# Will this change to a Trainium2 kernel pass its check?

The kernel runs 3 model parts in a row (amd135, samvit, qwen05) on the 8 cores of one Trainium2 chip. It is written with Tile and Bass and kept as a source tree under src/, which a build step joins into one file. The check builds it, runs it in the instruction-level simulator with the race detector on, and compares the outputs with a reference. The source before the change passes.

## The change

~~~diff
--- a/src/amd135/mlp.py
+++ b/src/amd135/mlp.py
@@ -21,6 +21,8 @@
     if j >= 2:
         pe.wait_ge(s.hid, 4 * r + j - 1)
         pe.wait_ge(s.hx, 16 * r + 16)
+    elif j == 1:
+        pe.wait_ge(s.x, 2 * r + 1)
     for side, place in enumerate((gate, up)):
         for c in range(6):
             n, at = place(r, c)
@@ -30,7 +32,7 @@
                 if c == 0:
                     pe.wait_ge(s.ld[n % 10], 32 * (n // 10 + 1))
             rows = (t.hT, t.hB)[j // 2][:, c]
-            last = pe.matmul(t.bank(2 * (j % 2) + side), rows, row(k, n, at + 512 * (j % 2), 512), start=c == 0, stop=c == 5)
+            last = pe.matmul(t.bank(2 - 2 * (j % 2) + side), rows, row(k, n, at + 512 * (j % 2), 512), start=c == 0, stop=c == 5)
         last.then_inc(s.gu, 1)
 def turn(k, r, j):
     t, s = k.t, k.s
@@ -46,7 +48,7 @@
         n, at = down(r, c)
         if side == 1 and c == 0:
             pe.wait_ge(s.ld[n % 10], 32 * (n // 10 + 1))
-        last = wide(pe, t.pair(2 * side), t.hidT[:, 8 * side + c], row(k, n, at, 768), c == 0, c == 7)
+        last = wide(pe, t.pair(1 + side), t.hidT[:, 8 * side + c], row(k, n, at, 768), c == 0, c == 7)
     if c1 == 8:
         last.then_inc(s.dn, 1)
 def act(k, r):
@@ -62,7 +64,7 @@
             if j == 2:
                 a.wait_ge(s.rx, 16 * r + 16)
             over = (t.stat[:, 1:2], t.rB[:])[j // 2]
-            a.activation(t.sg[:, j % 2], t.bank(2 * (j % 2)), ACT.Silu, scale=over).then_inc(s.sg, 1)
+            a.activation(t.sg[:, j % 2], t.bank(2 - 2 * (j % 2)), ACT.Silu, scale=over).then_inc(s.sg, 1)
         if j:
             a.wait_ge(s.th, 4 * r + j)
             dst = t.hidT[:, 4 * j - 4 : 4 * j].rearrange("p c n -> p (c n)")
@@ -75,6 +77,6 @@
         v.wait_ge(s.sg, 4 * r + j + 1)
         if 4 * r + j >= 2:
             v.wait_ge(s.th, 4 * r + j - 1)
-        up_, over = t.bank(2 * (j % 2) + 1), (t.stat[:, 1:2], t.rB[:])[j // 2]
+        up_, over = t.bank(3 - 2 * (j % 2)), (t.stat[:, 1:2], t.rB[:])[j // 2]
         v.scalar_tensor_tensor(t.hid[:, j % 2, 0:512], up_, over, t.sg[:, j % 2], ALU.mult, ALU.mult).then_inc(s.hid, 1)
 
--- a/src/amd135/qkv.py
+++ b/src/amd135/qkv.py
@@ -10,6 +10,8 @@
     for i, (first, pair) in enumerate(((WQ, 2), (WV, 1))):
         n, _ = narrow(r, first)
         pe.wait_ge(s.ld[n % 10], 32 * (n // 10 + 1))
+        if i:
+            pe.wait_ge(s.x, 2 * r)
         for c in range(6):
             last = wide(pe, t.pair(pair), t.hT[:, c], row(k, *narrow(r, first + c), 768), c == 0, c == 5)
             if i == 0 and c in (1, 4):
--- a/src/common/halves.py
+++ b/src/common/halves.py
@@ -15,14 +15,15 @@
     k.act.copy(t.po[:], t.pair(2)[:, 0:768]).then_inc(s.po, 1)
     k.pool.wait_ge(s.po, i + 1)
     sends.to_neighbour(k, [(t.pr[:], t.po[:], s.px, 16)], s.lpx)
-def residual(k, i, ready, more):
+def rows16(k, i):
     t, s, v = k.t, k.s, k.dve
     v.wait_ge(s.px, 16 * i + 16)
     v.tensor_tensor(t.x[:], t.x[:], t.pr[:], ALU.add).then_inc(s.xr, 1)
     v.wait_ge(s.dn, 2 * i + 2)
     v.wait_ge(s.xr, i + 1)
-    v.tensor_tensor(t.xb[:], t.x[:], t.pair(0)[:, 0:768], ALU.add).then_inc(s.xb, 1)
-    if more:
-        v.wait_ge(s.xb, ready)
-        v.tensor_tensor(t.x[:], t.x[:], t.pair(0)[:, 0:768], ALU.add).then_inc(s.x, 1)
+    v.tensor_tensor(t.xb[:], t.x[:], t.pair(1)[:, 0:768], ALU.add).then_inc(s.xb, 1)
+def residual(k, ready):
+    t, s = k.t, k.s
+    k.dve.wait_ge(s.xb, ready)
+    k.dve.tensor_tensor(t.x[:], t.x[:], t.pair(1)[:, 0:768], ALU.add).then_inc(s.x, 1)
 
--- a/src/common/out.py
+++ b/src/common/out.py
@@ -26,11 +26,13 @@
         last = wide(k.pe, t.pair(0), t.mixT[:, c], row(k, *place(c), 768), c == 0 and bias is None, c == 5)
     if part:
         last.then_inc(s.o, 1)
+def rows16(k, r):
+    t, s = k.t, k.s
+    k.dve.wait_ge(s.o, r + 1)
+    k.dve.tensor_tensor(t.xb[:], t.x[:], t.pair(0)[:, 0:768], ALU.add).then_inc(s.xb, 1)
 def residual(k, r, ready=0):
     t, s = k.t, k.s
     k.dve.wait_ge(s.o, r + 1)
-    if ready:
-        k.dve.tensor_tensor(t.xb[:], t.x[:], t.pair(0)[:, 0:768], ALU.add).then_inc(s.xb, 1)
-        k.dve.wait_ge(s.xb, ready)
+    k.dve.wait_ge(s.xb, ready)
     k.dve.tensor_tensor(t.x[:], t.x[:], t.pair(0)[:, 0:768], ALU.add).then_inc(s.x, 1)
 
--- a/src/samvit/mlp.py
+++ b/src/samvit/mlp.py
@@ -25,12 +25,12 @@
         pe.wait_ge(s.hx, 48)
     elif j == 0:
         pe.wait_ge(s.ht, 2 * NORM + 4)
-    wide(pe, t.pair(j % 2), bias(k, B_UP + j % 2), t.brow, True, False)
+    wide(pe, t.pair(1 - j % 2), bias(k, B_UP + j % 2), t.brow, True, False)
     for c in range(6):
         n, at = up(c, j % 2)
         if j == 0 and c % 4 == 0:
             pe.wait_ge(s.ld[n % 10], 32 * (n // 10 + 1))
-        last = wide(pe, t.pair(j % 2), (t.hT, t.hB)[j // 2][:, c], row(k, n, at, 768), False, c == 5)
+        last = wide(pe, t.pair(1 - j % 2), (t.hT, t.hB)[j // 2][:, c], row(k, n, at, 768), False, c == 5)
     last.then_inc(s.gu, 1)
 def turn(k, j):
     t, s = k.t, k.s
@@ -40,7 +40,7 @@
     flips(k.pe, t.bank16(6 + j % 2), t.hid[:, j % 2], 0, 6, t.eye[:, 0], 6).then_inc(s.th, 1)
 def product(k, side, c0, c1):
     t, s, pe = k.t, k.s, k.pe
-    pair = t.pair(2 * side)
+    pair = t.pair(1 + side)
     if side == 0 and c0 == 0:
         wide(pe, pair, bias(k, B_DOWN), t.brow, True, False)
     if side == 1:
@@ -59,7 +59,7 @@
         a.wait_ge(s.gu, GU0 + j + 1)
         if j >= 2:
             a.wait_ge(s.th, HID0 + j - 1)
-        a.activation(t.hid[:, j % 2], t.pair(j % 2)[:, 0:768], ACT.Gelu_apprx_tanh).then_inc(s.hid, 1)
+        a.activation(t.hid[:, j % 2], t.pair(1 - j % 2)[:, 0:768], ACT.Gelu_apprx_tanh).then_inc(s.hid, 1)
     a.preload_act_table_set(EXP_LOG)
 def dve(k):
     t, s, v = k.t, k.s, k.dve
--- a/src/schedule.py
+++ b/src/schedule.py
@@ -41,6 +41,8 @@
                 pe.warm(k, 5, 18)
                 k.act.preload_act_table_set(norm.EXP_LOG)
             norm.rms(k, 2 * r, consts.gain(k, 6 * r))
+            if r:
+                halves.residual(k, 2 * r)
             if r == 0:
                 consts.build_turns(k)
             qkv.products(k, r)
@@ -57,15 +59,16 @@
             out.turn(k, r, 1)
             out.turned(k, r, 1)
             out.product(k, r, 1, weight)
-            out.residual(k, r, 2 * r + 1)
+            out.rows16(k, r)
             gather.release(k, r)
             norm.rms(k, 2 * r + 1, consts.gain(k, 12 + 6 * r))
+            out.residual(k, r, 2 * r + 1)
             halves.swap_rows(k, r, True)
             if r == 1:
                 consts.build_later(k)
             mlp.emit(k, r)
             halves.send_part(k, r)
-            halves.residual(k, r, 2 * r + 2, r < LAYERS - 1)
+            halves.rows16(k, r)
         finish.hand_over(k, 2 * LAYERS)
         for sem, n in ((s.lk, 48 * LAYERS), (s.lv, 64 * LAYERS), (s.crl, 16 * LAYERS)):
             k.pool.wait_ge(sem, n)
@@ -95,7 +98,7 @@
         halves.swap_rows(k, sam_config.ROUND, False)
         sam_mlp.emit(k)
         halves.send_part(k, sam_config.ROUND)
-        halves.residual(k, sam_config.ROUND, 7, False)
+        halves.rows16(k, sam_config.ROUND)
         sam_finish.hand_over(k)
         k.sp.wait_ge(s.y0a, 32)
         for sem, n in ((s.lpk, 16), (s.lpv, 16), (s.ly0, 4), (s.ly1, 4), (s.lhx, 80), (s.lpx, 48)):
~~~

## Review

The change moves PSUM pairs in the MLP files, delays the 32-bit residual behind the norm, and adds waits on s.x. The question here is what order src/schedule.py gives to norm, products, output, residual and exchange.

~~~text
$ cat -n src/schedule.py | sed -n '1,80p'
1	from src import feed
2	from src.amd135 import attend, finish, gather, mlp, plan, qkv
3	from src.amd135.config import LAYERS
4	from src.common import consts, halves, norm, out, pe
5	from src.common.kinds import BF, CORES, P
6	from src.qwen05 import begin, cache
7	from src.qwen05 import config as q_config
8	from src.qwen05 import finish as q_finish
9	from src.qwen05 import mix as q_mix
10	from src.qwen05 import mlp as q_mlp
11	from src.qwen05 import norm as q_norm
12	from src.qwen05 import out as q_out
13	from src.qwen05 import qkv as q_qkv
14	from src.qwen05 import scores as q_scores
15	from src.samvit import attend as sam_attend
16	from src.samvit import config as sam_config
17	from src.samvit import finish as sam_finish
18	from src.samvit import mlp as sam_mlp
19	from src.samvit import plan as sam_plan
20	from src.samvit import qkv as sam_qkv
21	from src.samvit import swap
22	AMD135 = """knock ring kg vg kt eye mask maskw vecs cs csr x xb hT ra rb kr qr kT vA qT mE mL mT pT rs4 mix mixT sg hid hidT stat
23	xs brow hank turn mnew tabT vrow gains hank32 cs2 tq tabB kn hB rB pr po"""
24	SAMVIT = "knock ring eye vecs brow hank x xb hT kT vA qT mE mT pT rs4 mix mixT hid hidT stat lnst xs kp vp kn kpos xq hB pr po"
25	QWEN05 = """ring eye vecs turn ones ones32 mnew stat kpos xq pgh pgx yq qx qa qs qm qh qk qc qg qn vt ma mb mc nm d28 qw qwn rq qo mx
26	ph px pt pgt sq hq yp yb yo"""
27	def first_meeting(k):
28	    t, nc = k.t, k.nc
29	    nc.gpsimd.memset(t.knock[:], 0.0)
30	    with k.tc.collective(replica_groups=[list(range(CORES))], shared_outs=[t.knocks[:]], sems=1) as cc:
31	        inc = cc.remote_dma_broadcast_einops(t.knocks[:], t.knock[:], remote_sem=cc.sems[0], repeat="R p f -> S p R f")
32	        cc.wait_inc(cc.sems[0], inc, acquire=[t.knocks[:]], block_collective=True)
33	def amd135(k):
34	    s = k.s
35	    shared = [d[:, :, :] for d in (*k.keys_all[0].values(), *k.keys_all[1].values(), *k.values_all[0], *k.values_all[1])]
36	    tensors = k.used(AMD135) + shared
37	    with k.tc.tile_critical(done=k.ended(tensors, (s.ep, s.ea, s.ev, s.eg, s.es))):
38	        feed.early(k)
39	        for r in range(LAYERS):
40	            if r == 0:
41	                pe.warm(k, 5, 18)
42	                k.act.preload_act_table_set(norm.EXP_LOG)
43	            norm.rms(k, 2 * r, consts.gain(k, 6 * r))
44	            if r == 0:
45	                consts.build_turns(k)
46	            qkv.products(k, r)
47	            qkv.turns(k, r)
48	            qkv.leave(k, r)
49	            if r == 0:
50	                consts.build_masks(k)
51	            gather.keys_and_values(k, r)
52	            if r == 0:
53	                consts.spread_bias(k)
54	            attend.emit(k, r)
55	            weight = lambda c, r=r: plan.narrow(r, plan.WO + c)
56	            out.product(k, r, 0, weight)
57	            out.turn(k, r, 1)
58	            out.turned(k, r, 1)
59	            out.product(k, r, 1, weight)
60	            out.residual(k, r, 2 * r + 1)
61	            gather.release(k, r)
62	            norm.rms(k, 2 * r + 1, consts.gain(k, 12 + 6 * r))
63	            halves.swap_rows(k, r, True)
64	            if r == 1:
65	                consts.build_later(k)
66	            mlp.emit(k, r)
67	            halves.send_part(k, r)
68	            halves.residual(k, r, 2 * r + 2, r < LAYERS - 1)
69	        finish.hand_over(k, 2 * LAYERS)
70	        for sem, n in ((s.lk, 48 * LAYERS), (s.lv, 64 * LAYERS), (s.crl, 16 * LAYERS)):
71	            k.pool.wait_ge(sem, n)
72	        k.pool.wait_ge(s.lxa, 16)
73	        k.close((s.dn, 4), (s.po, 2), (s.xb, 4))
74	def samvit(k):
75	    s = k.s
76	    tensors = k.used(SAMVIT) + [k.y0_all[:, :, :], k.y1_all[:, :, :]]
77	    with k.tc.tile_critical(done=k.ended(tensors, (s.ep, s.ea, s.ev, s.eg, s.es))):
78	        feed.late(k)
79	        k.pe.wait_ge(s.xb, 4)
80	        norm.layer(k, sam_config.NORM, 0, (s.xa, 16), k.t.xs, sam_config.G_A, sam_config.B_A)
~~~

The order in amd135 is norm, products, turns, attention, out, norm, swap_rows, mlp, send_part, residual; feed.late and samvit follow. The question is how samvit and qwen05 go on.

~~~text
$ cat -n src/schedule.py | sed -n '74,150p'
74	def samvit(k):
75	    s = k.s
76	    tensors = k.used(SAMVIT) + [k.y0_all[:, :, :], k.y1_all[:, :, :]]
77	    with k.tc.tile_critical(done=k.ended(tensors, (s.ep, s.ea, s.ev, s.eg, s.es))):
78	        feed.late(k)
79	        k.pe.wait_ge(s.xb, 4)
80	        norm.layer(k, sam_config.NORM, 0, (s.xa, 16), k.t.xs, sam_config.G_A, sam_config.B_A)
81	        sam_finish.begin(k)
82	        sam_qkv.products(k)
83	        sam_qkv.leave(k)
84	        swap.keys_and_values(k)
85	        swap.send_input(k)
86	        cache.turn(k)
87	        sam_attend.emit(k)
88	        weight = lambda i: sam_plan.narrow(sam_plan.WO + i)
89	        out.product(k, sam_config.ROUND, 0, weight, (sam_qkv.bias(k, sam_config.B_O), k.t.brow))
90	        out.turn(k, sam_config.ROUND, 1)
91	        out.turned(k, sam_config.ROUND, 1)
92	        out.product(k, sam_config.ROUND, 1, weight)
93	        out.residual(k, sam_config.ROUND)
94	        norm.layer(k, sam_config.NORM + 1, 1, (s.x, sam_config.X0 + 1), k.t.x, sam_config.G_M, sam_config.B_M)
95	        halves.swap_rows(k, sam_config.ROUND, False)
96	        sam_mlp.emit(k)
97	        halves.send_part(k, sam_config.ROUND)
98	        halves.residual(k, sam_config.ROUND, 7, False)
99	        sam_finish.hand_over(k)
100	        k.sp.wait_ge(s.y0a, 32)
101	        for sem, n in ((s.lpk, 16), (s.lpv, 16), (s.ly0, 4), (s.ly1, 4), (s.lhx, 80), (s.lpx, 48)):
102	            k.pool.wait_ge(sem, n)
103	        k.close((s.dn, 6), (s.po, 3), (s.xb, 7))
104	def qwen05(k):
105	    t, s = k.t, k.s
106	    tensors = k.used(QWEN05)
107	    with k.tc.tile_critical(done=k.ended(tensors, (s.ep, s.ea, s.ev, s.eg, s.es))):
108	        begin.emit(k)
109	        q_norm.emit(k, t.qx[:], q_config.G_A, t.qh[:], 1, 1, 0, 6)
110	        q_finish.clear(k)
111	        q_qkv.products(k)
112	        q_qkv.turns(k)
113	        q_scores.products(k)
114	        q_scores.maxima(k)
115	        q_scores.weights(k)
116	        q_mix.products(k)
117	        q_mix.leave(k)
118	        q_out.product(k)
119	        q_norm.emit(k, t.px[:], q_config.G_M, t.ph[:], 10, 20, 3, 7)
120	        q_out.gather(k)
121	        q_mlp.products(k)
122	        q_mlp.gates(k)
123	        q_mlp.down(k)
124	        q_finish.emit(k)
125	        for sem, n in ((s.lpg, 32), (s.ly2, 8)):
126	            k.pool.wait_ge(sem, n)
127	        for arm in k.pool.switch_core_id(n=128):
128	            if arm.logical % 8 == 0:
129	                k.pool.wait_ge(s.lhq, 8)
130	        k.close((s.qp, 16), (s.qa, 5), (s.qd, 33))
131	def run(k):
132	    nc = k.nc
133	    k.y1_all = nc.dram_tensor("y1_all", [P, CORES, 768], BF)
134	    k.y0_all = nc.dram_tensor("y0_all", [P, CORES, 768], BF)
135	    gather.buffers(k)
136	    first_meeting(k)
137	    consts.load(k)
138	    consts.build(k)
139	    amd135(k)
140	    samvit(k)
141	    first = k.me < 1
142	    with k.tc.tile_critical(done={(k.s.sy, 1): [k.y1_all[:, :, :]]}):
143	        k.sp.wait_ge(k.s.y1a, 32)
144	        k.sp.wait_ge(k.s.pga, 16)
145	        k.sp.clobber_nop([k.sp.lower_ap(k.y1_all[:, :, :])])
146	        k.sp.sem_inc(k.s.sy, 1)
147	    for out_, rows in ((k.outs[0], k.y0_all), (k.outs[1], k.y1_all)):
148	        dst = out_[:, :].rearrange("(r p) f -> p r f", r=CORES)
149	        nc.sync.dma_start(dst, rows[:, :, :], cond=first, bounds_check="skip_entire_dma")
150	    qwen05(k)
~~~

The question is which banks and semaphores the unchanged amd135 MLP uses on PE, ACT and DVE.

~~~text
$ cat -n src/amd135/mlp.py | sed -n '1,80p'
1	from src.amd135.plan import down, gate, up
2	from src.common.kinds import ACT, ALU
3	from src.common.norm import EXP_LOG
4	from src.common.pe import flips, wide
5	from src.common.stream import row
6	UNITS = 4
7	def emit(k, r):
8	    for j in range(UNITS):
9	        gate_up(k, r, j)
10	        if j:
11	            turn(k, r, j - 1)
12	    product(k, r, 1, 0, 4)
13	    turn(k, r, UNITS - 1)
14	    product(k, r, 0, 0, 3)
15	    product(k, r, 1, 4, 8)
16	    product(k, r, 0, 3, 8)
17	    act(k, r)
18	    dve(k, r)
19	def gate_up(k, r, j):
20	    t, s, pe = k.t, k.s, k.pe
21	    if j >= 2:
22	        pe.wait_ge(s.hid, 4 * r + j - 1)
23	        pe.wait_ge(s.hx, 16 * r + 16)
24	    for side, place in enumerate((gate, up)):
25	        for c in range(6):
26	            n, at = place(r, c)
27	            if j == 0:
28	                if side == 0 and c % 3 == 0:
29	                    pe.wait_ge(s.ht, 4 * r + 3 + c // 3)
30	                if c == 0:
31	                    pe.wait_ge(s.ld[n % 10], 32 * (n // 10 + 1))
32	            rows = (t.hT, t.hB)[j // 2][:, c]
33	            last = pe.matmul(t.bank(2 * (j % 2) + side), rows, row(k, n, at + 512 * (j % 2), 512), start=c == 0, stop=c == 5)
34	        last.then_inc(s.gu, 1)
35	def turn(k, r, j):
36	    t, s = k.t, k.s
37	    k.pe.wait_ge(s.hid, 4 * r + j + 1)
38	    if j >= 2:
39	        k.pe.wait_ge(s.hT2, 4 * r + j - 1)
40	    flips(k.pe, t.bank16(6 + j % 2), t.hid[:, j % 2], 0, 4, t.eye[:, 0], 4).then_inc(s.th, 1)
41	def product(k, r, side, c0, c1):
42	    t, s, pe = k.t, k.s, k.pe
43	    if side == 1:
44	        pe.wait_ge(s.hT2, 4 * r + 3 + c0 // 4)
45	    for c in range(c0, c1):
46	        n, at = down(r, c)
47	        if side == 1 and c == 0:
48	            pe.wait_ge(s.ld[n % 10], 32 * (n // 10 + 1))
49	        last = wide(pe, t.pair(2 * side), t.hidT[:, 8 * side + c], row(k, n, at, 768), c == 0, c == 7)
50	    if c1 == 8:
51	        last.then_inc(s.dn, 1)
52	def act(k, r):
53	    t, s, a = k.t, k.s, k.act
54	    a.preload_act_table(ACT.Silu)
55	    a.wait_ge(s.rs, 2 * r + 2)
56	    a.wait_ge(s.hk, 8)
57	    for j in range(UNITS + 1):
58	        if j < UNITS:
59	            a.wait_ge(s.gu, 8 * r + 2 * j + 1)
60	            if 4 * r + j >= 2:
61	                a.wait_ge(s.hid, 4 * r + j - 1)
62	            if j == 2:
63	                a.wait_ge(s.rx, 16 * r + 16)
64	            over = (t.stat[:, 1:2], t.rB[:])[j // 2]
65	            a.activation(t.sg[:, j % 2], t.bank(2 * (j % 2)), ACT.Silu, scale=over).then_inc(s.sg, 1)
66	        if j:
67	            a.wait_ge(s.th, 4 * r + j)
68	            dst = t.hidT[:, 4 * j - 4 : 4 * j].rearrange("p c n -> p (c n)")
69	            a.copy(dst, t.bank16(6 + (j - 1) % 2)[:, 0:512]).then_inc(s.hT2, 1)
70	    a.preload_act_table_set(EXP_LOG)
71	def dve(k, r):
72	    t, s, v = k.t, k.s, k.dve
73	    for j in range(UNITS):
74	        v.wait_ge(s.gu, 8 * r + 2 * j + 2)
75	        v.wait_ge(s.sg, 4 * r + j + 1)
76	        if 4 * r + j >= 2:
77	            v.wait_ge(s.th, 4 * r + j - 1)
78	        up_, over = t.bank(2 * (j % 2) + 1), (t.stat[:, 1:2], t.rB[:])[j // 2]
79	        v.scalar_tensor_tensor(t.hid[:, j % 2, 0:512], up_, over, t.sg[:, j % 2], ALU.mult, ALU.mult).then_inc(s.hid, 1)
~~~

The question is what swap_rows, send_part and residual of the halves file read, write and wait on.

~~~text
$ cat -n src/common/halves.py | sed -n '1,40p'
1	from src.common import sends
2	from src.common.kinds import ALU
3	def swap_rows(k, i, rms):
4	    t, s = k.t, k.s
5	    flat = lambda ap: ap[:].rearrange("p c n -> p (c n)")
6	    jobs = [(flat(t.hB), flat(t.hT), s.hx, 16)]
7	    if rms:
8	        k.pool.wait_ge(s.rs, 2 * i + 2)
9	        jobs.append((t.rB[:], t.stat[:, 1:2], s.rx, 16))
10	    k.pool.wait_ge(s.ht, 4 * i + 4)
11	    sends.to_neighbour(k, jobs, s.lhx)
12	def send_part(k, i):
13	    t, s = k.t, k.s
14	    k.act.wait_ge(s.dn, 2 * i + 1)
15	    k.act.copy(t.po[:], t.pair(2)[:, 0:768]).then_inc(s.po, 1)
16	    k.pool.wait_ge(s.po, i + 1)
17	    sends.to_neighbour(k, [(t.pr[:], t.po[:], s.px, 16)], s.lpx)
18	def residual(k, i, ready, more):
19	    t, s, v = k.t, k.s, k.dve
20	    v.wait_ge(s.px, 16 * i + 16)
21	    v.tensor_tensor(t.x[:], t.x[:], t.pr[:], ALU.add).then_inc(s.xr, 1)
22	    v.wait_ge(s.dn, 2 * i + 2)
23	    v.wait_ge(s.xr, i + 1)
24	    v.tensor_tensor(t.xb[:], t.x[:], t.pair(0)[:, 0:768], ALU.add).then_inc(s.xb, 1)
25	    if more:
26	        v.wait_ge(s.xb, ready)
27	        v.tensor_tensor(t.x[:], t.x[:], t.pair(0)[:, 0:768], ALU.add).then_inc(s.x, 1)
~~~

The question is what the output projection reads, writes and waits on.

~~~text
$ cat -n src/common/out.py | sed -n '1,45p'
1	from src.common.kinds import ALU
2	from src.common.pe import flips, wide
3	from src.common.stream import row
4	def turn(k, r, part):
5	    t, s = k.t, k.s
6	    k.pe.wait_ge(s.mi, 3 * r + 2 + part)
7	    if part:
8	        k.pe.wait_ge(s.tm, 4 * r + 2)
9	    first, count = ((0, 4), (4, 2))[part]
10	    flips(k.pe, t.bank16(2), t.mix, first, count, t.eye[:, 0]).then_inc(s.tm, 1)
11	def turned(k, r, part):
12	    t, s = k.t, k.s
13	    k.dve.wait_ge(s.tm, 4 * r + 2 * part + 1)
14	    first, count = ((0, 4), (4, 2))[part]
15	    dst = t.mixT[:, first : first + count].rearrange("p c n -> p (c n)")
16	    k.dve.tensor_copy(dst, t.bank16(2)[:, 0 : 128 * count]).then_inc(s.tm, 1)
17	def product(k, r, part, place, bias=None):
18	    t, s = k.t, k.s
19	    n, _ = place(0)
20	    k.pe.wait_ge(s.ld[n % 10], 32 * (n // 10 + 1))
21	    k.pe.wait_ge(s.tm, 4 * r + 2 * part + 2)
22	    first, count = ((0, 4), (4, 2))[part]
23	    for c in range(first, first + count):
24	        if c == 0 and bias is not None:
25	            wide(k.pe, t.pair(0), *bias, True, False)
26	        last = wide(k.pe, t.pair(0), t.mixT[:, c], row(k, *place(c), 768), c == 0 and bias is None, c == 5)
27	    if part:
28	        last.then_inc(s.o, 1)
29	def residual(k, r, ready=0):
30	    t, s = k.t, k.s
31	    k.dve.wait_ge(s.o, r + 1)
32	    if ready:
33	        k.dve.tensor_tensor(t.xb[:], t.x[:], t.pair(0)[:, 0:768], ALU.add).then_inc(s.xb, 1)
34	        k.dve.wait_ge(s.xb, ready)
35	    k.dve.tensor_tensor(t.x[:], t.x[:], t.pair(0)[:, 0:768], ALU.add).then_inc(s.x, 1)
~~~

The question is what the norm reads from x or xb, which banks it uses and on which engines.

~~~text
$ cat -n src/common/norm.py | sed -n '1,80p'
1	from src.common.kinds import ACT, ALU
2	from src.common.pe import flips, warm
3	EXP_LOG = "natural_log_exp_and_others"
4	def rms(k, n, gains):
5	    t, s = k.t, k.s
6	    k.act.wait_ge(s.xb, n)
7	    if n and n % 2 == 0:
8	        k.act.wait_ge(s.lpx, 8 * n)
9	    k.act.activation(t.ra[:], t.xb[:], ACT.Square, scale=768.0**-0.5, accum_out=t.stat[:, 0:1]).then_inc(s.ss, 1)
10	    k.act.wait_ge(s.ss, n + 1)
11	    root(k, n, t.stat[:, 0:1], t.stat[:, 1:2]).then_inc(s.rs, 1)
12	    turn(k, n, n)
13	    for half in range(2):
14	        k.dve.wait_ge(s.tp, 2 * n + half + 1)
15	        src = t.bank16(6 + half)[:, 0:384].rearrange("p (c n) -> p c n", c=3)
16	        k.dve.tensor_tensor(t.hT[:, 3 * half : 3 * half + 3], src, gains(3 * half, 3 * half + 3), ALU.mult).then_inc(s.ht, 1)
17	def root(k, n, mean, over, scale=1.0):
18	    t, s, a = k.t, k.s, k.act
19	    a.activation(over, mean, ACT.Ln, bias=t.stat[:, 3:4], scale=scale).then_inc(s.st3, 1)
20	    a.wait_ge(s.st3, n + 1)
21	    return a.activation(over, over, ACT.Exp, scale=-0.5)
22	def turn(k, n, ready):
23	    t, s = k.t, k.s
24	    if n:
25	        warm(k, 3, 5)
26	    k.pe.wait_ge(s.xb, ready)
27	    for half in range(2):
28	        flips(k.pe, t.bank16(6 + half), t.xb, 3 * half, 3, t.eye[:, 0], 6).then_inc(s.tp, 1)
29	    if n:
30	        warm(k, 3, 2)
31	def layer(k, n, i, need, rows, gain, bias):
32	    t, s, v = k.t, k.s, k.dve
33	    v.wait_ge(*need)
34	    st = t.lnst
35	    for half in range(2):
36	        last = v.bn_stats(st[:, 6 * half : 6 * half + 6], rows[:, 384 * half : 384 * half + 384])
37	    last.then_inc(s.bn, 1)
38	    v.wait_ge(s.bn, 2 * i + 1)
39	    v.bn_aggr(st[:, 12:14], st[:, 0:12]).then_inc(s.bn, 1)
40	    k.act.wait_ge(s.bn, 2 * i + 2)
41	    root(k, n, st[:, 13:14], st[:, 15:16]).then_inc(s.rs, 1)
42	    v.wait_ge(s.rs, n + 1)
43	    v.tensor_scalar(t.xb[:], rows[:], st[:, 12:13], st[:, 15:16], ALU.subtract, ALU.mult).then_inc(s.xb, 1)
44	    turn(k, n, n + 1)
45	    for c in range(6):
46	        if c % 3 == 0:
47	            v.wait_ge(s.tp, 2 * n + c // 3 + 1)
48	        src = t.bank16(6 + c // 3)[:, 128 * (c % 3) :][:, 0:128]
49	        g, b = t.vecs[:, gain + c : gain + c + 1], t.vecs[:, bias + c : bias + c + 1]
50	        last = v.tensor_scalar(t.hT[:, c], src, g, b, ALU.mult, ALU.add)
51	        if c % 3 == 2:
52	            last.then_inc(s.ht, 1)
~~~

The printed lines show the amd135 MLP's gate and up products in banks 0 to 3, its down product in pairs 0 and 2, and its transposes in bank16 6 and 7. Hazards so far: pair 0 against the late x add, s.x counts. The question is where s.x, s.xb, s.xr and X0 are incremented or waited on.

~~~text
$ grep -rnE 's\.(x|xb|xr)\b|X0\b|"x"' src
src/samvit/config.py:7:X0 = 4
src/samvit/finish.py:5:    k.dve.tensor_copy(t.x[:], t.xs[:]).then_inc(s.x, 1)
src/samvit/finish.py:8:    k.pool.wait_ge(s.xb, 7)
src/schedule.py:73:        k.close((s.dn, 4), (s.po, 2), (s.xb, 4))
src/schedule.py:79:        k.pe.wait_ge(s.xb, 4)
src/schedule.py:94:        norm.layer(k, sam_config.NORM + 1, 1, (s.x, sam_config.X0 + 1), k.t.x, sam_config.G_M, sam_config.B_M)
src/schedule.py:103:        k.close((s.dn, 6), (s.po, 3), (s.xb, 7))
src/common/norm.py:6:    k.act.wait_ge(s.xb, n)
src/common/norm.py:26:    k.pe.wait_ge(s.xb, ready)
src/common/norm.py:43:    v.tensor_scalar(t.xb[:], rows[:], st[:, 12:13], st[:, 15:16], ALU.subtract, ALU.mult).then_inc(s.xb, 1)
src/common/halves.py:21:    v.tensor_tensor(t.x[:], t.x[:], t.pr[:], ALU.add).then_inc(s.xr, 1)
src/common/halves.py:23:    v.wait_ge(s.xr, i + 1)
src/common/halves.py:24:    v.tensor_tensor(t.xb[:], t.x[:], t.pair(0)[:, 0:768], ALU.add).then_inc(s.xb, 1)
src/common/halves.py:26:        v.wait_ge(s.xb, ready)
src/common/halves.py:27:        v.tensor_tensor(t.x[:], t.x[:], t.pair(0)[:, 0:768], ALU.add).then_inc(s.x, 1)
src/common/arena.py:25:    ("x", [768], F32, None),
src/common/out.py:33:        k.dve.tensor_tensor(t.xb[:], t.x[:], t.pair(0)[:, 0:768], ALU.add).then_inc(s.xb, 1)
src/common/out.py:34:        k.dve.wait_ge(s.xb, ready)
src/common/out.py:35:    k.dve.tensor_tensor(t.x[:], t.x[:], t.pair(0)[:, 0:768], ALU.add).then_inc(s.x, 1)
src/amd135/finish.py:5:    k.pool.wait_ge(s.xb, value)
~~~

PE helpers wide, warm and flips occur in the changed paths. The question is which bank warm writes and what width wide covers.

~~~text
$ cat -n src/common/pe.py | sed -n '1,60p'
1	from src.common.kinds import P
2	def wide(pe, dst, lhsT, rhs, start, stop):
3	    pe.matmul(dst[:, 0:512], lhsT, rhs[:, 0:512], start=start, stop=stop)
4	    return pe.matmul(dst[:, 512:768], lhsT, rhs[:, 512:768], start=start, stop=stop)
5	def flips(pe, bank16, src, first, count, eye, step=None):
6	    last = None
7	    for i in range(count):
8	        c = first + i
9	        cols = src[:, 128 * c : 128 * c + 128] if step is None else src[:, c : c + 127 * step + 1 : step]
10	        last = pe.transpose(bank16[:, 128 * i : 128 * i + 128], cols, eye)
11	    return last
12	def warm(k, bank, count):
13	    zero = k.t.knock[:, 0:1]
14	    for _ in range(count):
15	        k.pe.matmul(k.t.bank(bank), zero.broadcast_to([P, P]), zero.broadcast_to([P, 512]), start=True, stop=True)
16	def add(pe, out, lhsT, rhs, start=False, stop=False):
17	    return pe.matmul(out, lhsT, rhs, start=start, stop=stop, skip_group_check=True)
~~~

pe.py line 15 shows warm writes a whole bank, and norm.py line 25 calls it for bank 3 whenever n is not zero, ahead of its wait. The question is where common/ defines bank and pair.

~~~text
$ grep -rnE 'bank|pair\b|def clear|def close' src/common
src/common/sends.py:8:def to_pair(k, dst, src, arrived, left):
src/common/norm.py:15:        src = t.bank16(6 + half)[:, 0:384].rearrange("p (c n) -> p c n", c=3)
src/common/norm.py:28:        flips(k.pe, t.bank16(6 + half), t.xb, 3 * half, 3, t.eye[:, 0], 6).then_inc(s.tp, 1)
src/common/norm.py:48:        src = t.bank16(6 + c // 3)[:, 128 * (c % 3) :][:, 0:128]
src/common/halves.py:15:    k.act.copy(t.po[:], t.pair(2)[:, 0:768]).then_inc(s.po, 1)
src/common/halves.py:24:    v.tensor_tensor(t.xb[:], t.x[:], t.pair(0)[:, 0:768], ALU.add).then_inc(s.xb, 1)
src/common/halves.py:27:        v.tensor_tensor(t.x[:], t.x[:], t.pair(0)[:, 0:768], ALU.add).then_inc(s.x, 1)
src/common/ctx.py:14:    def close(self, pe, act, dve):
src/common/arena.py:118:        self.pairs = [nc.alloc_psum_tensor(f"pair{i}", [P, 1024], F32) for i in range(BANKS // 2)]
src/common/arena.py:119:    def bank(self, i):
src/common/arena.py:121:    def bank16(self, i):
src/common/arena.py:122:        return self.bank(i).bitcast(BF)
src/common/arena.py:123:    def pair(self, i):
src/common/consts.py:108:    columns = t.bank16(6)[:, 0:NROWS]
src/common/pe.py:5:def flips(pe, bank16, src, first, count, eye, step=None):
src/common/pe.py:10:        last = pe.transpose(bank16[:, 128 * i : 128 * i + 128], cols, eye)
src/common/pe.py:12:def warm(k, bank, count):
src/common/pe.py:15:        k.pe.matmul(k.t.bank(bank), zero.broadcast_to([P, P]), zero.broadcast_to([P, 512]), start=True, stop=True)
src/common/softmax.py:8:    return k.t.bank(n % RING)
src/common/softmax.py:11:    src = k.t.bank(n % RING).rearrange("p (h c) -> p h c", h=per)
src/common/softmax.py:16:def flip_maxima(k, bank, g, n):
src/common/softmax.py:20:        last = add(k.pe, bank[0:66, at : at + width], k.t.mE[:, g], eye[:, 0:width], start=at == 0, stop=True)
src/common/softmax.py:32:    src = t.pair(2 + m % 2)[:].rearrange("p (a n) -> p a n", a=2)[:, :, 0 : 4 * n].rearrange("p a (h n) -> p a h n", n=n)
src/common/softmax.py:38:    return k.t.pair(2 + m % 2)
src/common/softmax.py:42:    src = t.bank(3)[:, 0:260].rearrange("p (h e) -> p h e", e=65)
src/common/out.py:10:    flips(k.pe, t.bank16(2), t.mix, first, count, t.eye[:, 0]).then_inc(s.tm, 1)
src/common/out.py:16:    k.dve.tensor_copy(dst, t.bank16(2)[:, 0 : 128 * count]).then_inc(s.tm, 1)
src/common/out.py:25:            wide(k.pe, t.pair(0), *bias, True, False)
src/common/out.py:26:        last = wide(k.pe, t.pair(0), t.mixT[:, c], row(k, *place(c), 768), c == 0 and bias is None, c == 5)
src/common/out.py:33:        k.dve.tensor_tensor(t.xb[:], t.x[:], t.pair(0)[:, 0:768], ALU.add).then_inc(s.xb, 1)
src/common/out.py:35:    k.dve.tensor_tensor(t.x[:], t.x[:], t.pair(0)[:, 0:768], ALU.add).then_inc(s.x, 1)
~~~

norm.py lines 25 and 30 call warm on bank 3, which the new halves residual would read as part of pair 1 if pairs are adjacent banks. The question is whether arena.py maps bank 3 into pair 1.

~~~text
$ cat -n src/common/arena.py | sed -n '108,128p'
108	                at[name] = top
109	                top += -(-n // 64) * 64
110	            else:
111	                host, _, more = place[1:].partition("+")
112	                at[name] = at[host] + int(more or 0)
113	        base = -(-nc.sbuf_base // 64) * 64
114	        self.slab = nc.alloc_sbuf_tensor("arena", [P, top + base - nc.sbuf_base], mybir.dt.uint8)
115	        self.names = [row[0] for row in ROWS]
116	        for name, shape, kind, _ in ROWS:
117	            setattr(self, name, nc.alloc_sbuf_tensor_at(name, [P, *shape], kind, offset=base + at[name]))
118	        self.pairs = [nc.alloc_psum_tensor(f"pair{i}", [P, 1024], F32) for i in range(BANKS // 2)]
119	    def bank(self, i):
120	        return self.pairs[i // 2][:, 512 * (i % 2) : 512 * (i % 2) + 512]
121	    def bank16(self, i):
122	        return self.bank(i).bitcast(BF)
123	    def pair(self, i):
124	        return self.pairs[i]
~~~

Reordered DVE work and the new s.x wait could block; the question is which lines of src/ wait on s.dn, s.px or s.o, and the value of LAYERS.

~~~text
$ grep -rnE 's\.(dn|px|o)\b|LAYERS =|LAYERS,' src
src/samvit/mlp.py:54:        last.then_inc(s.dn, 1)
src/samvit/plan.py:19:    return [(s.qkv, 7), (s.qkv, 8), (s.qkv, 9), (s.o, 3), (s.gu, 20), (s.dn, 6), (s.dn, 6)]
src/feed.py:2:from src.amd135.config import LAYERS, LOADS
src/schedule.py:73:        k.close((s.dn, 4), (s.po, 2), (s.xb, 4))
src/schedule.py:103:        k.close((s.dn, 6), (s.po, 3), (s.xb, 7))
src/common/halves.py:14:    k.act.wait_ge(s.dn, 2 * i + 1)
src/common/halves.py:17:    sends.to_neighbour(k, [(t.pr[:], t.po[:], s.px, 16)], s.lpx)
src/common/halves.py:20:    v.wait_ge(s.px, 16 * i + 16)
src/common/halves.py:22:    v.wait_ge(s.dn, 2 * i + 2)
src/common/out.py:28:        last.then_inc(s.o, 1)
src/common/out.py:31:    k.dve.wait_ge(s.o, r + 1)
src/amd135/config.py:1:LAYERS = 2
src/amd135/mlp.py:51:        last.then_inc(s.dn, 1)
src/amd135/plan.py:21:    return [(s.qkv, 3 * r + i) for i in (1, 2, 3)] + [(s.o, r + 1), (s.gu, 8 * r + 8), (s.gu, 8 * r + 8), (s.dn, 2 * r + 2)]
src/amd135/gather.py:1:from src.amd135.config import LAYERS, PAIRS, WINDOWS
~~~

The arena lines answer the mapping question: bank 3 is columns 512 to 1023 of pair 1. LAYERS is 2. No detector rule for PSUM was read, so reporting is likely. The question is whether the check reports PE writing bank 3 against the DVE reads of pair 1.

## Verdict

1. The change moves down side 0 from pair 0 to pair 1, swaps gate/up pairs, and puts x adds after the norm.
2. Main hazard: arena.py 119-124 make bank 3 columns 512-1023 of pair 1; residual reads 0-767. norm.py 24-25 call warm(k, 3, 5) before line 26 waits on s.xb; pe.py 15 writes all 512 columns of bank 3. For r=1, n=2, these follow layer 0's last PE product. DVE still waits for s.px and s.dn before xb = x + pair(1). Nothing orders it against these warms. Pair 0 was untouched by these warms before.
3. The late x add also reads pair 1 after norm line 14, when line 25 has written bank 3, and nothing orders it against the warms of line 30. The V product's s.x >= 2 wait stands after both. Columns 512-767 would also be wrong.
4. Layer MLP, j=1 in pair 0: s.x >= 2r+1 orders the late out add. j=2 and j=3 wait on s.hid; side 0 follows turn 3, which waits hid 4r+4.
5. Counts: s.x reaches 3 in amd135, 4 in samvit begin, 5 in out, matching X0+1. DVE issues each add before work depending on PE's new waits, so no cycle is seen.
6. Open: the detector's PSUM rule was not read. The unordered PE write against the DVE read weighs most: data race.

Forecast: data race.

## The check

~~~text
tile_stack_amd135_samvit_qwen05.py: 44 modules, 1774 lines
E   concourse.bass_interp.WorkerRaceCondition: Worker process crashed during simulation: 5 (exit code 1)
E   Worker 5 raised bass_rust.PsumBankConflict: PSUM bank conflict (core 4): DVE READ(pair1) and the earlier PE WRITE(pair1) both use PSUM bank 3, partitions 0-31, and nothing orders them: the earlier instruction is PE instruction #581 and engine DVE is only synchronized with PE instructions through #576. Two engines may not access one 2048-byte PSUM bank within the same 32-partition quadrant at the same time, reads included and whether or not their bytes overlap (here partitions 0-127 on PE and 0-127 on DVE): the bank is one single-ported RAM per partition and the hardware does not arbitrate. On trn2 the NEFF runs to completion and NRT reports TRAINIUM_NC_ERROR_TYPE_PSUM_COLLISION (NRT_EXEC_COMPLETED_WITH_ERR, code 1004), a colliding read can return corrupted data and a colliding Activation or DVE write is mostly dropped; measured for every pairing of a PE write, an Activation read or write and a DVE read or write in one block, clean across quadrants and across banks. Order the two with a semaphore wait, or put them on different banks. (neuron-cc's scheduler fences such pairs, in a 
E   Prior Instruction I-1892 :  PE Matmult out=[dt.float32@pair1_set+512:[[1024, 128], [1, 512]]] in=[dt.bfloat16@timed_kernel/knock_182_set:[[16, 128], [0, 512]], dt.bfloat16@timed_kernel/knock_182_set:[[16, 128], [0, 128]]] start_tensor_calc=True stop_tensor_calc=True tile_size=(128, 128) tile_position=(0, 0)  layer=timed_kernel
E   Current Instruction I-1880 : DVE TensorTensor wait:S[xr]>=1 out=[dt.bfloat16@timed_kernel/xb_114_set:[[768, 128], [1, 768]]] in=[dt.float32@timed_kernel/x_113_set:[[768, 128], [1, 768]], dt.float32@pair1_set:[[1024, 128], [1, 768]]] op=AluOpType.add  update:S[xb]++1 layer=timed_kernel
E   Prior WRITE AP: PhysicalAccessPattern(ap=[[1024, 128], [1, 512]], offset=512, dtype=dt.float32, dynamic_ap_info=None, memref='pair1', memsetref='pair1_set', shape_register=None, bass_ap=None)
E   Current READ AP: PhysicalAccessPattern(ap=[[1024, 128], [1, 768]], offset=0, dtype=dt.float32, dynamic_ap_info=None, memref='pair1', memsetref='pair1_set', shape_register=None, bass_ap=None)
E   Prior Instruction Traceback:
E     File "test_sim_stack_amd135_samvit_qwen05.py", line 1161, in test_tile_stack_amd135_samvit_qwen05
E       _rtest()
E     File "test_sim_stack_amd135_samvit_qwen05.py", line 867, in test_tile_stack_amd135_samvit_qwen05
E       _ret = tile_stack_amd135_samvit_qwen05_kernel(tc, ins, outs)
E     File "src/main.py:20, in tile_stack_amd135_samvit_qwen05_kernel
E       schedule__run(common_ctx__Ctx(tc, ins, outs))
E     File "src/schedule.py:142, in schedule__run
E       schedule__amd135(k)
E     File "src/schedule.py:43, in schedule__amd135
E       common_norm__rms(k, 2 * r, common_consts__gain(k, 6 * r))
E     File "src/common/norm.py:12, in common_norm__rms
E       common_norm__turn(k, n, n)
E     File "src/common/norm.py:25, in common_norm__turn
E       common_pe__warm(k, 3, 5)
E     File "src/common/pe.py:15, in common_pe__warm
E       k.pe.matmul(k.t.bank(bank), zero.broadcast_to([common_kinds__P, common_kinds__P]), zero.broadcast_to([common_kinds__P, 512]), start=True, stop=True)
E   Current Instruction Traceback:
E     File "test_sim_stack_amd135_samvit_qwen05.py", line 1161, in test_tile_stack_amd135_samvit_qwen05
E       _rtest()
E     File "test_sim_stack_amd135_samvit_qwen05.py", line 867, in test_tile_stack_amd135_samvit_qwen05
E       _ret = tile_stack_amd135_samvit_qwen05_kernel(tc, ins, outs)
E     File "src/main.py:20, in tile_stack_amd135_samvit_qwen05_kernel
E       schedule__run(common_ctx__Ctx(tc, ins, outs))
E     File "src/schedule.py:142, in schedule__run
E       schedule__amd135(k)
E     File "src/schedule.py:71, in schedule__amd135
E       common_halves__rows16(k, r)
E     File "src/common/halves.py:24, in common_halves__rows16
E       v.tensor_tensor(t.xb[:], t.x[:], t.pair(1)[:, 0:768], common_kinds__ALU.add).then_inc(s.xb, 1)
1 failed
~~~

## Finding the cause

The run confirmed the hazard: on core 4, DVE reads pair1 after a PE write to bank 3 from norm.py line 25, with no order between them. The question is whether a warm bank chosen by the parity of n cures it and leaves the change's waits enough elsewhere.

The message PsumBankConflict names PE's warm matmul (norm.py line 25, bank 3) and DVE's xb add at halves.py line 24, which reads pair(1) columns 0 to 767, hence banks 2 and 3. For n=2, PE runs warm right after the last down product of layer 0 and before its wait on s.xb. The change set this off by moving down side 0 and the residual from pair 0 to pair 1. The late x add reads pair 1 too. At even n, bank 1 is free: its last MLP reader is DVE at j=3, and PE's turn 3 waits for s.hid 4r+4, raised by that instruction. At odd n, pair 0 holds the output product, so bank 3 stays the right choice.

~~~diff
--- a/src/common/norm.py
+++ b/src/common/norm.py
@@ -22,12 +22,12 @@
 def turn(k, n, ready):
     t, s = k.t, k.s
     if n:
-        warm(k, 3, 5)
+        warm(k, 1 + 2 * (n % 2), 5)
     k.pe.wait_ge(s.xb, ready)
     for half in range(2):
         flips(k.pe, t.bank16(6 + half), t.xb, 3 * half, 3, t.eye[:, 0], 6).then_inc(s.tp, 1)
     if n:
-        warm(k, 3, 2)
+        warm(k, 1 + 2 * (n % 2), 2)
 def layer(k, n, i, need, rows, gain, bias):
     t, s, v = k.t, k.s, k.dve
     v.wait_ge(*need)
~~~

The check should pass. The warm matmuls at n=2 and n=4 write bank 1, free since s.hid of the last MLP unit, and those at n=1, 3 and 5 write bank 3 while DVE reads pair 0. The s.x waits order the late adds before PE reuses their pairs, so outputs likely match the reference.

~~~text
tile_stack_amd135_samvit_qwen05.py: 44 modules, 1774 lines
Relative error of output 0 in the simulator: 5.973e-03
Relative error of output 1 in the simulator: 7.606e-03
Relative error of output 2 in the simulator: 8.269e-03
1 passed
~~~

The fix was run again with one part left out at a time (lines of the changed kernel):
- src/common/norm.py:25: needed; without it: E   concourse.bass_interp.WorkerRaceCondition: Worker process crashed during simulation: 1 (exit code 1)
- src/common/norm.py:30: needed; without it: E   concourse.bass_interp.WorkerRaceCondition: Worker process crashed during simulation: 5 (exit code 1), 7 (exit code 1), 8 (exit code 1)

## Why

The change moved the down product of side 0 and the adds in src/common/halves.py from pair 0 to pair 1. In src/common/arena.py, bank 3 is columns 512 to 1023 of pair 1, and the xb add reads columns 0 to 767. At n=2, norm.py line 25 issued warm matmuls into bank 3 before PE's wait on s.xb. The failing run reported PsumBankConflict on core 4 between such a warm and the xb add, with nothing ordering them. Bank 1 for even n passed; leaving out the edit at line 25 or line 30 gave WorkerRaceCondition, without the accesses printed. In these runs, the check failed where a warm at even n wrote a bank of the pair that the halves adds read, and passed where both warms at even n wrote a bank outside that pair.

Read before the verdict: src/schedule.py:1-80, src/schedule.py:74-150, src/amd135/mlp.py:1-80, src/common/halves.py:1-40, src/common/out.py:1-45, src/common/norm.py:1-80, src/common/pe.py:1-60, src/common/arena.py:108-128.
